# Will this change to a Trainium2 kernel pass its check?

The kernel runs 3 model parts in a row (ditxl, bertb, codegen350) on the 8 cores of one Trainium2 chip. It is written with Tile and Bass and kept as a source tree under src/, which a build step joins into one file. The check builds it, runs it in the instruction-level simulator with the race detector on, and compares the outputs with a reference. The source before the change passes.

## The change

~~~diff
--- a/src/bertb/ff.py
+++ b/src/bertb/ff.py
@@ -8,23 +8,25 @@
     t, s, pe, act = k.t, k.s, k.pe, k.act
     pe.wait_ge(s.rows_u, 16)
     pe.wait_ge(s.ro_act, 4)
+    at = lambda q, i: k.bank(UP[q])[:, c.L * i : c.L * i + c.L]
     for q in range(3):
-        out = k.bank(UP[q])[:, : PER * c.L]
+        for i in range(PER):
+            m = PER * q + i
+            pe.matmul(at(q, i), t.b_up[:], t.ident[: c.HC, m : m + 1].to_broadcast([c.HC, c.L]), start=i == 0, stop=False, skip_group_check=True)
+    for q in range(3):
         for i in range(PER):
             m = PER * q + i
             if m % 6 == 0:
                 n = c.WUP[m // 6]
                 w = (t.b_wup0, t.b_wup1, t.b_wup2, t.b_wup3)[m // 6]
                 pe.wait_ge(k.ring[n % RING], 16 * (n // RING + 1))
-            o = out[:, c.L * i : c.L * i + c.L]
-            pe.matmul(o, t.b_up[:], t.ident[: c.HC, m : m + 1].to_broadcast([c.HC, c.L]), start=True, stop=False)
             for j in range(c.KC):
                 if m == 0:
                     pe.wait_ge(s.bo_dve, 7 + j)
-                last = pe.matmul(o, w[:, j, 128 * (m % 6) : 128 * (m % 6) + 128], t.b_x1[:, j, :], start=False, stop=j == c.KC - 1)
+                last = pe.matmul(at(q, i), w[:, j, 128 * (m % 6) : 128 * (m % 6) + 128], t.b_x1[:, j, :], start=False, stop=j == c.KC - 1, skip_group_check=True)
         last.then_inc(s.bu_pe, 1)
         act.wait_ge(s.bu_pe, q + 1)
-        act.activation(t.b_hid[:, PER * q : PER * q + PER, :], out.rearrange("p (m l) -> p m l", l=c.L), ACT.Gelu_apprx_tanh).then_inc(s.bu_act, 1)
+        act.activation(t.b_hid[:, PER * q : PER * q + PER, :], k.bank(UP[q])[:, : PER * c.L].rearrange("p (m l) -> p m l", l=c.L), ACT.Gelu_apprx_tanh).then_inc(s.bu_act, 1)
 def residual(k):
     t, s, dve = k.t, k.s, k.dve
     dve.wait_ge(s.bo_dve, 12)
--- a/src/common/sems.py
+++ b/src/common/sems.py
@@ -1,6 +1,6 @@
 from src.common.stream import NAMES as STREAM
 DITXL = (
-    "rows_m rows_1 rows_d co_pe co_dve md_pe md_act md_dve md_h md_ha x_m1 x_m2 sd_pe sd_dve sd_act x_st ln_nm ln_ev ln_evd ln_tp qk_pe qk_act qk_dve own_pe own_dve "
+    "rows_m rows_1 rows_d co_pe co_dve md_pe md_act md_dve md_h md_ha x_m1 x_m2 sd_pe sd_dve sd_act x_st ln_nm ln_ev ln_evd ln_tp qk_pe qk_act qk_dve qv_pe qv_act qt_pe qt_act qt_dve own_pe own_dve "
     "x_mix0 x_mix1 op_pe op_dve op_act x_h2_00 x_h2_01 x_h2_02 x_h2_10 x_h2_11 x_h2_12 up_pe up_act dn_pe dn_dve "
     "x_ff_00 x_ff_01 x_ff_02 x_ff_10 x_ff_11 x_ff_12 rd_pe rd_dve "
     "ro_pe ro_act x_y0_0 x_y0_1"
--- a/src/ditxl/heads.py
+++ b/src/ditxl/heads.py
@@ -7,21 +7,19 @@
     return attn.Heads(c.NT, c.E, c.AUG, c.SCALE, (0, 2, 6), (4, 5), (t.d_qT0, t.d_qT1), (t.d_kT0, t.d_kT1), t.d_vA, t.d_pT, t.d_nmax, t.d_rec, t.d_mix, zero)
 def run(k):
     a, s, pe = heads(k), k.s, k.pe
-    tile = lambda i: (attn.s_tile(k, a, 0, i), attn.maximum(k, a, 0, i))
-    qkv.qk(k, 0, 0), qkv.empty_q(k, 0)
-    qkv.qk(k, 1, 0), qkv.empty_k(k, 0)
-    qkv.qk(k, 0, 1), qkv.empty_q(k, 1)
-    pe.wait_ge(s.qk_act, 1)
-    pe.wait_ge(s.qk_dve, 1)
-    tile(0), tile(1)
-    qkv.qk(k, 1, 1), qkv.empty_k(k, 1)
-    qkv.v(k, 0), qkv.empty_v(k, 0)
-    pe.wait_ge(s.qk_dve, 2)
-    tile(2)
-    qkv.v(k, 1), qkv.empty_v(k, 1)
-    for i in range(3, c.NT):
-        tile(i)
-    pe.wait_ge(s.qk_act, 4)
-    mod.second(k, 4)
-    attn.second_half(k, a)
+    qkv.tokens(k)
+    qkv.v(k, 0)
+    qkv.turn(k, 0)
+    qkv.v(k, 1)
+    qkv.turn(k, 1)
+    pe.wait_ge(s.qt_act, 1)
+    for i in range(c.NT):
+        if i < 3:
+            pe.wait_ge((s.qt_dve, s.qt_act, s.qt_dve)[i], (1, 2, 2)[i])
+        attn.s_tile(k, a, 0, i), attn.maximum(k, a, 0, i)
+    pe.wait_ge(s.qv_act, 2)
+    bank = a.o_banks[1]
+    attn.second_half(k, a, [
+        lambda: mod.second_sums(k, bank, 0, 18), lambda: mod.second_sums(k, bank, 18, 36), lambda: mod.second_rest(k, bank),
+        lambda: None, lambda: mod.second_rows(k, bank)])
 
--- a/src/ditxl/mod.py
+++ b/src/ditxl/mod.py
@@ -22,27 +22,34 @@
     k.dve.wait_ge(k.s.su_pool, IDENT + 1)
     for m in range(2):
         k.dve.reduce_sum(k.t.half16[:, m : m + 1], k.t.ident_f[:16, 8 * m : 8 * m + 8], axis=AX.X).then_inc(k.s.hf_dve, 1)
-def partial(k, bank, w, load, n, mine, rows, pe_at, dve_at):
+def sums(k, ps, w, blocks, load, first):
+    t, s, pe = k.t, k.s, k.pe
+    pe.wait_ge(k.ring[load % RING], 16 * (load // RING + 1))
+    pe.wait_ge(s.md_dve, 3)
+    for b in blocks:
+        pe.matmul(ps[:, b : b + 1], w[:, 128 * b : 128 * b + 128], t.d_silu[:, 0:1], start=first and b == blocks[0], stop=False, skip_group_check=True)
+def rest(k, ps, w, n, load, mine, pe_at):
     t, s, pe, dve = k.t, k.s, k.pe, k.dve
-    for i in (load, load + 1):
-        pe.wait_ge(k.ring[i % RING], 16 * (i // RING + 1))
-    pe.wait_ge(s.md_dve, 3)
-    ps = k.bank(bank)
+    pe.wait_ge(k.ring[load % RING], 16 * (load // RING + 1))
     for b in range(n):
-        for j in range(2):
-            last = pe.matmul(ps[:, b : b + 1], w[j][:, 128 * b : 128 * b + 128], t.d_silu[: w[j].shape[0], j : j + 1], start=j == 0, stop=j == 1)
+        last = pe.matmul(ps[:, b : b + 1], w[:, 128 * b : 128 * b + 128], t.d_silu[:16, 1:2], start=False, stop=True, skip_group_check=True)
     last.then_inc(s.md_pe, 1)
     dve.wait_ge(s.md_pe, pe_at + 1)
     dve.tensor_copy(mine[:], ps[:, :n]).then_inc(s.md_dve, 1)
+def rows(k, ps, n, mine, out, pe_at, dve_at):
+    t, s, pe, dve = k.t, k.s, k.pe, k.dve
     pe.wait_ge(s.md_dve, dve_at + 1)
     pe.wait_ge(s.su_pool, IDENT + 1)
     pe.matmul(ps[:n, :128], mine[:], t.ident_f[:], start=True, stop=True).then_inc(s.md_pe, 1)
     dve.wait_ge(s.md_pe, pe_at + 2)
-    dve.tensor_copy(rows[:], ps[:n, :128]).then_inc(s.md_dve, 1)
+    dve.tensor_copy(out[:], ps[:n, :128]).then_inc(s.md_dve, 1)
     k.pool.wait_ge(s.md_dve, dve_at + 2)
 def first(k, bank):
     t = k.t
-    partial(k, bank, (t.d_wm1, t.d_wm1b), c.WM1, c.M1, t.d_m1, t.d_m1r, 1, 3)
+    ps = k.bank(bank)
+    sums(k, ps, t.d_wm1, range(c.M1), c.WM1, True)
+    rest(k, ps, t.d_wm1b, c.M1, c.WM1 + 1, t.d_m1, 1)
+    rows(k, ps, c.M1, t.d_m1, t.d_m1r, 1, 3)
     exchange.gather(k, t.d_m1a[:].rearrange("q (f n) -> q f n", n=128), t.d_m1r[:], k.s.x_m1, "R (m f) n -> S (m R) f n", m=2)
 def first_total(k, bank):
     t, s, pe, dve = k.t, k.s, k.pe, k.dve
@@ -73,9 +80,13 @@
             act.activation(t.d_hT[:, j, :], t.d_xT[:, j, :], ACT.Identity, bias=sh, scale=sc).then_inc(s.md_ha, 1)
         else:
             dve.tensor_scalar(t.d_hT[:, j, :], t.d_xT[:, j, :], sc, sh, ALU.mult, ALU.add).then_inc(s.md_h, 1)
-def second(k, bank):
+def second_sums(k, bank, b0, b1):
+    sums(k, k.bank(bank), k.t.d_wm2, range(b0, b1), c.WM2, b0 == 0)
+def second_rest(k, bank):
+    rest(k, k.bank(bank), k.t.d_wm2b, c.M2, c.WM2 + 1, k.t.d_m2, 4)
+def second_rows(k, bank):
     t = k.t
-    partial(k, bank, (t.d_wm2, t.d_wm2b), c.WM2, c.M2, t.d_m2, t.d_m2r, 4, 7)
+    rows(k, k.bank(bank), c.M2, t.d_m2, t.d_m2r, 4, 7)
     exchange.gather(k, t.d_m2a[:], t.d_m2r[:], k.s.x_m2, "R b f -> S b R f")
 def second_total(k, bank):
     t, s, pe, dve = k.t, k.s, k.pe, k.dve
--- a/src/ditxl/plan.py
+++ b/src/ditxl/plan.py
@@ -20,6 +20,7 @@
 def early(at):
     x, at = run(at, ("d_x", [128, NT, D], BF, "load", "ln1"), ("d_xh", [128, 3, D], BF, "ln1", "ln1"))
     p, _ = run(x[0][3], ("d_pT", [128, 2, NT, T], BF, "attn", "attn"))
+    qk, _ = run(x[0][3], ("d_qk", [128, NT, 288], BF, "qkv", "qkv"))
     xt, at = run(at, ("d_xT", [128, KC, T], BF, "ln1", "ln1"), ("d_wm1", [128, 128 * M1], BF, "load", "ln1"), ("d_wm1b", [16, 128 * M1], BF, "load", "ln1"))
     w, _ = run(xt[0][3], ("d_wm2", [128, 128 * M2], BF, "qkv", "attn"), ("d_wm2b", [16, 128 * M2], BF, "qkv", "attn"))
     rest, at = run(
@@ -27,7 +28,7 @@
         ("d_hT", [128, KC, T], BF, "ln1", "qkv"), ("d_wqkv", [128, 3, KC, 144], BF, "load", "qkv"),
         *((f"d_{n}T{h}", [128, T], BF, "load", "attn") for n in "qk" for h in range(2)), ("d_vA", [128, NT, 2, E + 1], BF, "load", "attn"),
     )
-    return x + p + xt + w + rest, at
+    return x + p + qk + xt + w + rest, at
 def middle(at):
     return run(at, ("d_wo", [128, KC, D], BF, "load", "oproj"), ("d_wup", [128, KC, 576], BF, "load", "battn"), ("d_wdn", [128, 5, D], BF, "load", "nout"))
 def rows(at):
--- a/src/ditxl/qkv.py
+++ b/src/ditxl/qkv.py
@@ -1,8 +1,9 @@
 from src.common.kernel import ACT, ALU
 from src.common.stream import RING
 from src.ditxl import config as c
-QK_BANK = {(0, 0): 0, (1, 0): 2, (0, 1): 4, (1, 1): 6}
+TILE_BANK = (6, 7, 0, 1, 2, 3)
 V_BANK = (4, 5)
+TURN_BANK = ((6, 0), (2, 6))
 def fixed(k):
     t, s, pool = k.t, k.s, k.pool
     todo = [(t.d_vA[:, :, :, c.E : c.E + 1], 1.0)] + [(v[64:128, :], 0.0) for v in (t.d_qT0, t.d_kT0, t.d_qT1, t.d_kT1)]
@@ -12,46 +13,52 @@
         pool.wait_ge(s.su_fix, i)
         pool.memset(out, value).then_inc(s.su_fix, 1)
 FIXED = 7
-def qk(k, i, h):
+def tokens(k):
     t, s, pe = k.t, k.s, k.pe
-    load = c.WQ + i
-    pe.wait_ge(k.ring[load % RING], 16 * (load // RING + 1))
-    ps = k.bank(QK_BANK[i, h], 2)
+    for i in (c.WQ, c.WK):
+        pe.wait_ge(k.ring[i % RING], 16 * (i // RING + 1))
     for j in range(c.KC):
-        if (i, h) == (0, 0):
-            pe.wait_ge((s.md_h, s.md_h, s.md_ha)[j % 3], (2 * (j // 3) + 1, 2 * (j // 3) + 2, j // 3 + 1)[j % 3])
-        w = t.d_wqkv[:, i, j, c.E * h : c.E * h + c.E]
-        for a, n in ((0, 512), (512, 256)):
-            last = pe.matmul(ps[: c.E, a : a + n], w, t.d_hT[:, j, a : a + n], start=j == 0, stop=j == c.KC - 1)
-    last.then_inc(s.qk_pe, 1)
+        pe.wait_ge((s.md_h, s.md_h, s.md_ha)[j % 3], (2 * (j // 3) + 1, 2 * (j // 3) + 2, j // 3 + 1)[j % 3])
+        for n in range(c.NT):
+            last = pe.matmul(k.bank(TILE_BANK[n])[:, :288], t.d_hT[:, j, 128 * n : 128 * n + 128], t.d_wqkv[:, 0:2, j, :], start=j == 0, stop=j == c.KC - 1)
+            if j == c.KC - 1:
+                last.then_inc(s.qk_pe, 1)
+    for n in range(c.NT):
+        engine, done = ((k.act, s.qk_act), (k.dve, s.qk_dve))[n % 2]
+        engine.wait_ge(s.qk_pe, n + 1)
+        src = k.bank(TILE_BANK[n])[:, :288]
+        (engine.copy(t.d_qk[:, n, :], src) if engine is k.act else engine.tensor_copy(t.d_qk[:, n, :], src)).then_inc(done, 1)
 def v(k, u):
-    t, s, pe = k.t, k.s, k.pe
+    t, s, pe, act = k.t, k.s, k.pe, k.act
     if u == 0:
         pe.wait_ge(k.ring[c.WV % RING], 16 * (c.WV // RING + 1))
-        pe.wait_ge(s.qk_act, 2)
+        act.wait_ge(s.su_fix, FIXED)
     ps = k.bank(V_BANK[u])
     for i in range(3):
         for j in range(c.KC):
             n = 128 * (3 * u + i)
             last = pe.matmul(ps[:, 144 * i : 144 * i + 144], t.d_hT[:, j, n : n + 128], t.d_wqkv[:, 2, j, :], start=j == 0, stop=j == c.KC - 1)
-    last.then_inc(s.qk_pe, 1)
-def empty_q(k, h):
-    t, s, act = k.t, k.s, k.act
-    act.wait_ge(s.qk_pe, 2 * h + 1)
-    if h == 0:
-        act.wait_ge(s.su_fix, FIXED)
-    out = (t.d_qT0, t.d_qT1)[h][: c.E, :]
-    act.activation(out, k.bank(QK_BANK[0, h], 2)[: c.E, : c.T], ACT.Identity, bias=t.d_cols[: c.E, c.B_Q + h : c.B_Q + h + 1]).then_inc(s.qk_act, 1)
-def empty_k(k, h):
-    t, s, dve = k.t, k.s, k.dve
-    dve.wait_ge(s.qk_pe, 2 * h + 2)
+    last.then_inc(s.qv_pe, 1)
+    act.wait_ge(s.qv_pe, u + 1)
+    act.copy(t.d_vA[:, 3 * u : 3 * u + 3, :, : c.E], ps[:, :432].rearrange("p (i h e) -> p i h e", i=3, h=2)).then_inc(s.qv_act, 1)
+def turn(k, h):
+    t, s, pe, act, dve = k.t, k.s, k.pe, k.act, k.dve
+    pe.wait_ge(s.qk_act, 3)
+    pe.wait_ge(s.qk_dve, 3)
+    if h == 1:
+        pe.wait_ge(s.qt_act, 1)
+    for i in range(2):
+        ps = k.bank(TURN_BANK[h][i], 2)
+        for n in range(c.NT):
+            at = 144 * i + c.E * h
+            last = pe.matmul(ps[: c.E, 128 * n : 128 * n + 128], t.d_qk[:, n, at : at + c.E], t.ident[:], start=True, stop=True)
+        last.then_inc(s.qt_pe, 1)
+    q, kk = (t.d_qT0, t.d_qT1)[h], (t.d_kT0, t.d_kT1)[h]
+    col = lambda at: t.d_cols[: c.E, at + h : at + h + 1]
+    act.wait_ge(s.qt_pe, 2 * h + 1)
+    act.activation(q[: c.E, :], k.bank(TURN_BANK[h][0], 2)[: c.E, : c.T], ACT.Identity, bias=col(c.B_Q)).then_inc(s.qt_act, 1)
     if h == 0:
         dve.wait_ge(s.su_fix, FIXED)
-    out = (t.d_kT0, t.d_kT1)[h][: c.E, :]
-    dve.tensor_scalar(out, k.bank(QK_BANK[1, h], 2)[: c.E, : c.T], t.d_cols[: c.E, c.B_K + h : c.B_K + h + 1], None, ALU.add).then_inc(s.qk_dve, 1)
-def empty_v(k, u):
-    t, s, act = k.t, k.s, k.act
-    act.wait_ge(s.qk_pe, 5 + u)
-    ps = k.bank(V_BANK[u])[:, :432].rearrange("p (i h e) -> p i h e", i=3, h=2)
-    act.copy(t.d_vA[:, 3 * u : 3 * u + 3, :, : c.E], ps).then_inc(s.qk_act, 1)
+    dve.wait_ge(s.qt_pe, 2 * h + 2)
+    dve.tensor_scalar(kk[: c.E, :], k.bank(TURN_BANK[h][1], 2)[: c.E, : c.T], col(c.B_K), None, ALU.add).then_inc(s.qt_dve, 1)
 
~~~

## Review

The diff calls attn.second_half with a list of callbacks that issue mod.second_sums, second_rest and second_rows. Where are second_half, s_tile, maximum and the semaphores qk_act, qk_dve, qk_pe, md_dve and su_fix used in src/, and which files wait on them besides the changed ones?

~~~text
$ grep -rnE 'second_half|s_tile|def maximum|qk_act|qk_dve|qk_pe|su_fix|md_dve|mod\.second|qkv\.' src
src/ditxl/mod.py:13:    k.dve.tensor_copy(t.d_cc[:], ps).then_inc(s.md_dve, 1)
src/ditxl/mod.py:14:    k.act.wait_ge(s.md_dve, 1)
src/ditxl/mod.py:16:    k.dve.wait_ge(s.md_dve, 1)
src/ditxl/mod.py:17:    k.dve.tensor_scalar(t.d_half[:], t.d_cc[:], 0.5, None, ALU.mult).then_inc(s.md_dve, 1)
src/ditxl/mod.py:18:    k.dve.wait_ge(s.md_dve, 2)
src/ditxl/mod.py:20:    k.dve.scalar_tensor_tensor(t.d_silu[:], t.d_th[:], 1.0, t.d_half[:], ALU.add, ALU.mult).then_inc(s.md_dve, 1)
src/ditxl/mod.py:29:    pe.wait_ge(s.md_dve, 3)
src/ditxl/mod.py:36:    dve.tensor_copy(mine[:], ps[:, :n]).then_inc(s.md_dve, 1)
src/ditxl/mod.py:37:    pe.wait_ge(s.md_dve, dve_at + 1)
src/ditxl/mod.py:41:    dve.tensor_copy(rows[:], ps[:n, :128]).then_inc(s.md_dve, 1)
src/ditxl/mod.py:42:    k.pool.wait_ge(s.md_dve, dve_at + 2)
src/ditxl/mod.py:50:    pe.wait_ge(s.md_dve, 5)
src/ditxl/mod.py:60:    dve.tensor_add(t.d_sh1[:], v[:, :, 0], t.d_bm1[:, 0, :]).then_inc(s.md_dve, 1)
src/ditxl/mod.py:61:    dve.scalar_tensor_tensor(t.d_sc1[:], v[:, :, 1], 1.0, t.d_bm1[:, 1, :], ALU.add, ALU.add).then_inc(s.md_dve, 1)
src/ditxl/mod.py:64:    dve.wait_ge(s.md_dve, 7)
src/ditxl/mod.py:67:    act.wait_ge(s.md_dve, 7)
src/ditxl/mod.py:83:    pe.wait_ge(s.md_dve, 9)
src/ditxl/mod.py:90:    dve.tensor_add(t.d_mod[:].rearrange("p m f -> p (m f)"), k.bank(bank)[:, : c.M2], t.d_bm[:]).then_inc(s.md_dve, 1)
src/ditxl/mod.py:91:    dve.wait_ge(s.md_dve, 10)
src/ditxl/mod.py:92:    dve.tensor_mul(t.d_mbo[:], t.d_mod[:, 0, :], b[:, c.B_O : c.B_O + 9]).then_inc(s.md_dve, 1)
src/ditxl/mod.py:93:    dve.tensor_mul(t.d_mbd[:], t.d_mod[:, 3, :], b[:, c.B_DOWN : c.B_DOWN + 9]).then_inc(s.md_dve, 1)
src/ditxl/own.py:10:    dve.wait_ge(s.md_dve, 12)
src/ditxl/qkv.py:12:        pool.wait_ge(s.su_fix, i)
src/ditxl/qkv.py:13:        pool.memset(out, value).then_inc(s.su_fix, 1)
src/ditxl/qkv.py:26:    last.then_inc(s.qk_pe, 1)
src/ditxl/qkv.py:31:        pe.wait_ge(s.qk_act, 2)
src/ditxl/qkv.py:37:    last.then_inc(s.qk_pe, 1)
src/ditxl/qkv.py:40:    act.wait_ge(s.qk_pe, 2 * h + 1)
src/ditxl/qkv.py:42:        act.wait_ge(s.su_fix, FIXED)
src/ditxl/qkv.py:44:    act.activation(out, k.bank(QK_BANK[0, h], 2)[: c.E, : c.T], ACT.Identity, bias=t.d_cols[: c.E, c.B_Q + h : c.B_Q + h + 1]).then_inc(s.qk_act, 1)
src/ditxl/qkv.py:47:    dve.wait_ge(s.qk_pe, 2 * h + 2)
src/ditxl/qkv.py:49:        dve.wait_ge(s.su_fix, FIXED)
src/ditxl/qkv.py:51:    dve.tensor_scalar(out, k.bank(QK_BANK[1, h], 2)[: c.E, : c.T], t.d_cols[: c.E, c.B_K + h : c.B_K + h + 1], None, ALU.add).then_inc(s.qk_dve, 1)
src/ditxl/qkv.py:54:    act.wait_ge(s.qk_pe, 5 + u)
src/ditxl/qkv.py:56:    act.copy(t.d_vA[:, 3 * u : 3 * u + 3, :, : c.E], ps).then_inc(s.qk_act, 1)
src/ditxl/heads.py:10:    tile = lambda i: (attn.s_tile(k, a, 0, i), attn.maximum(k, a, 0, i))
src/ditxl/heads.py:11:    qkv.qk(k, 0, 0), qkv.empty_q(k, 0)
src/ditxl/heads.py:12:    qkv.qk(k, 1, 0), qkv.empty_k(k, 0)
src/ditxl/heads.py:13:    qkv.qk(k, 0, 1), qkv.empty_q(k, 1)
src/ditxl/heads.py:14:    pe.wait_ge(s.qk_act, 1)
(70 lines in all)
~~~

The grep showed waits on qk_act in src/ditxl/qkv.py and heads.py and the increment of qk_dve in qkv.py, but its 40 printed lines left out the definitions of s_tile and second_half; the diff names module attn. Which banks and semaphores do the score tiles and second half use?

~~~text
$ cat -n src/common/attn.py | sed -n '1,80p'
1	from src.common.kernel import ACT, ALU, AX
2	class Heads:
3	    def __init__(self, n, e, aug, scale, slots, o_banks, qT, kT, vA, pT, nmax, rec, mix, base):
4	        self.n, self.e, self.aug, self.scale, self.slots, self.o_banks = n, e, aug, scale, slots, o_banks
5	        self.qT, self.kT, self.vA, self.pT, self.nmax, self.rec, self.mix = qT, kT, vA, pT, nmax, rec, mix
6	        self.b = base
7	def slot(k, a, r):
8	    return k.bank(a.slots[r % 3], 2 if a.n > 4 else 1)
9	def spans(a):
10	    return [(x, min(512, 128 * a.n - x)) for x in range(0, 128 * a.n, 512)]
11	def s_tile(k, a, h, i):
12	    s, pe, n, b = k.s, k.pe, a.n, a.b
13	    if h == 0 and i >= 3:
14	        pe.wait_ge(s.at_max, b["max"] + i - 2)
15	    elif h == 1 and i == 0:
16	        pe.wait_ge(s.at_max, b["max"] + n - 1)
17	    elif h == 1 and i == 1:
18	        pe.wait_ge(s.at_row, b["row"] + 1)
19	    elif h == 1:
20	        pe.wait_ge(s.at_exp, b["exp"] + i - 1)
21	    r = i if h == 0 else n + 1 + 2 * i
22	    ps = slot(k, a, r)
23	    for x, w in spans(a):
24	        last = pe.matmul(ps[:, x : x + w], a.qT[h][:, 128 * i : 128 * i + 128], a.kT[h][:, x : x + w], start=True, stop=True)
25	    last.then_inc(s.at_pe, 1)
26	def maximum(k, a, h, i):
27	    s, dve, n = k.s, k.dve, a.n
28	    r = i if h == 0 else n + 1 + 2 * i
29	    dve.wait_ge(s.at_pe, a.b["pe"] + r + 1)
30	    dve.reduce_max(a.nmax[:, h * n + i : h * n + i + 1], slot(k, a, r)[:, : 128 * n], axis=AX.X, negate=True).then_inc(s.at_max, 1)
31	def row(k, a, h):
32	    s, pe, n, b = k.s, k.pe, a.n, a.b
33	    r = n if h == 0 else 3 * n + 1
34	    pe.wait_ge(s.at_max, b["max"] + n * (h + 1))
35	    if h == 1:
36	        pe.wait_ge(s.at_exp, b["exp"] + n - 1)
37	    ps = slot(k, a, r)
38	    for i in range(n):
39	        last = pe.matmul(ps[a.aug : a.aug + 1, 128 * i : 128 * i + 128], a.nmax[:, h * n + i : h * n + i + 1], k.t.ident[:], start=True, stop=True)
40	    last.then_inc(s.at_pe, 1)
41	def empty_row(k, a, h, engine):
42	    n = a.n
43	    r = n if h == 0 else 3 * n + 1
44	    engine.wait_ge(k.s.at_pe, a.b["pe"] + r + 1)
45	    out, ps = a.qT[h][a.aug : a.aug + 1, :], slot(k, a, r)[a.aug : a.aug + 1, : 128 * n]
46	    (engine.copy(out, ps) if engine is k.act else engine.tensor_copy(out, ps)).then_inc(k.s.at_row, 1)
47	def t_tile(k, a, h, i):
48	    s, pe, n, b = k.s, k.pe, a.n, a.b
49	    if i == 0:
50	        pe.wait_ge(s.at_row, b["row"] + h + 1)
51	    if h == 0:
52	        pe.wait_ge(s.at_max, b["max"] + n + i)
53	    elif i == 1:
54	        pe.wait_ge(s.at_exp, b["exp"] + n)
55	    elif i >= 3:
56	        pe.wait_ge(s.at_exp, b["exp"] + n + i - 2)
57	    r = n + 2 + 2 * i if h == 0 else 3 * n + 2 + i
58	    ps = slot(k, a, r)
59	    for x, w in spans(a):
60	        last = pe.matmul(ps[:, x : x + w], a.kT[h][:, 128 * i : 128 * i + 128], a.qT[h][:, x : x + w], start=True, stop=True)
61	    last.then_inc(s.at_pe, 1)
62	def exp(k, a, h, i):
63	    s, act, n = k.s, k.act, a.n
64	    r = n + 2 + 2 * i if h == 0 else 3 * n + 2 + i
65	    act.wait_ge(s.at_pe, a.b["pe"] + r + 1)
66	    act.activation(a.pT[:, h, i, :], slot(k, a, r)[:, : 128 * n], ACT.Exp, scale=a.scale).then_inc(s.at_exp, 1)
67	def pv(k, a, h, i):
68	    s, pe, n = k.s, k.pe, a.n
69	    pe.wait_ge(s.at_exp, a.b["exp"] + h * n + i + 1)
70	    w = a.e + 1
71	    o = k.bank(a.o_banks[h])
72	    for j in range(n):
73	        last = pe.matmul(o[:, w * j : w * j + w], a.pT[:, h, i, 128 * j : 128 * j + 128], a.vA[:, i, h, :w], start=i == 0 and j == 0, stop=i == n - 1, skip_group_check=True)
74	    if i == n - 1:
75	        last.then_inc(s.at_pv, 1)
76	def finish(k, a, h):
77	    s, dve, n, w = k.s, k.dve, a.n, a.e + 1
78	    o = k.bank(a.o_banks[h])[:, : n * w].rearrange("p (j w) -> p j w", w=w)
79	    dve.wait_ge(s.at_pv, a.b["pv"] + h + 1)
80	    if h == 1:
~~~

The grep printed no line of second_half, so its body is still unseen in src/common/attn.py. What does the rest of the file show about filler callbacks, the output banks and their first writes?

~~~text
$ cat -n src/common/attn.py | sed -n '81,130p'
81	        dve.wait_ge(s.at_mix, a.b["mix"] + 2)
82	    dve.reciprocal(a.rec[:], o[:, :, a.e : a.e + 1]).then_inc(s.at_mix, 1)
83	    dve.wait_ge(s.at_mix, a.b["mix"] + 2 * h + 1)
84	    dve.tensor_mul(a.mix[:, :, a.e * h : a.e * h + a.e], o[:, :, : a.e], a.rec[:].to_broadcast([128, n, a.e])).then_inc(s.at_mix, 1)
85	def second_half(k, a, fill=()):
86	    n, fill = a.n, iter(fill)
87	    more = lambda: next(fill, lambda: None)()
88	    row(k, a, 0)
89	    empty_row(k, a, 0, k.act)
90	    for i in range(n):
91	        s_tile(k, a, 1, i)
92	        maximum(k, a, 1, i)
93	        more()
94	        t_tile(k, a, 0, i)
95	        exp(k, a, 0, i)
96	        more()
97	        if i:
98	            pv(k, a, 0, i - 1)
99	    row(k, a, 1)
100	    empty_row(k, a, 1, k.dve)
101	    pv(k, a, 0, n - 1)
102	    finish(k, a, 0)
103	    for i in range(n):
104	        t_tile(k, a, 1, i)
105	        exp(k, a, 1, i)
106	        more()
107	        if i:
108	            pv(k, a, 1, i - 1)
109	    pv(k, a, 1, n - 1)
110	    finish(k, a, 1)
~~~

src/common/attn.py lines 85-110 run the five callbacks between score tiles, and pv line 73 starts head 1 in o_banks[1]. Hazards to settle: bank 5 reuse by the modulation sums, bytes of d_qk, bank reuse in tokens and turn, cyclic waits, and early bias writes into the UP banks of src/bertb/ff.py. Which banks and counts do the src/bertb lines give?

~~~text
$ grep -rnE 'bank\(|BANK|^UP|^[A-Z]+ = |bo_dve|bo_pe|ro_act|rows_u|b_up' src/bertb
src/bertb/ff.py:5:UP, DOWN, STATS = (1, 2, 3), (4, 5), (6, 7)
src/bertb/ff.py:6:PER = c.HC // 3
src/bertb/ff.py:9:    pe.wait_ge(s.rows_u, 16)
src/bertb/ff.py:10:    pe.wait_ge(s.ro_act, 4)
src/bertb/ff.py:12:        out = k.bank(UP[q])[:, : PER * c.L]
src/bertb/ff.py:20:            pe.matmul(o, t.b_up[:], t.ident[: c.HC, m : m + 1].to_broadcast([c.HC, c.L]), start=True, stop=False)
src/bertb/ff.py:23:                    pe.wait_ge(s.bo_dve, 7 + j)
src/bertb/ff.py:30:    dve.wait_ge(s.bo_dve, 12)
src/bertb/ff.py:40:            out = k.bank(DOWN[f // 3])[:, c.L * (f % 3) : c.L * (f % 3) + c.L]
src/bertb/ff.py:50:        out = k.bank(DOWN[g])[:, : 3 * c.L].rearrange("p (f l) -> p f l", l=c.L)
src/bertb/config.py:3:AUG = 64
src/bertb/config.py:4:SCALE = 0.125
src/bertb/config.py:5:EPS = 1e-5
src/bertb/config.py:6:HC = 24
src/bertb/plan.py:6:    return run(at, ("b_rows", [ROWS, 128], BF, "load", "qkv"), ("b_cols", [128, ROWS], F32, "qkv", "cout"), ("b_up", [HC, 128], BF, "load", "bup"))
src/bertb/plan.py:7:UP, DN = [128, KC, 768], [128, 6, D]
src/bertb/load.py:10:        (c.C_UP, "codegen350_b_up", 4), (c.C_DOWN, "codegen350_b_down", 8),
src/bertb/load.py:13:    sp.dma_start(t.b_up[:], k.ins["bertb_b_up"].rearrange("(n p) -> n p", p=128)).then_inc(k.s.rows_u, 16)
src/bertb/qkv.py:6:BANKS = (0, 4, 5)
src/bertb/qkv.py:12:    ps = k.bank(bank, dt=BF)[:, : c.ROWS]
src/bertb/qkv.py:39:            ps = k.bank(BANKS[i])[:, : c.T]
src/bertb/qkv.py:48:    ps = [k.bank(b)[:, : c.T] for b in BANKS]
src/bertb/qkv.py:64:    ps = k.bank(BANKS[2], dt=BF)[:, : c.T]
src/bertb/heads.py:5:BASE = dict(pe=4 * N + 2, max=2 * N, row=2, exp=2 * N, pv=2, mix=4)
src/bertb/heads.py:8:    a = attn.Heads(c.NT, c.E, c.AUG, c.SCALE, qkv.BANKS, (6, 7), (t.b_qT0, t.b_qT1), (t.b_kT0, t.b_kT1), t.b_vA, t.b_pT, t.b_nmax, t.b_rec, t.b_mix, BASE)
src/bertb/out.py:4:BANK = 0
src/bertb/out.py:8:    ps = k.bank(BANK, dt=BF)[: c.L, : c.D]
src/bertb/oproj.py:11:    dve.tensor_tensor(t.b_xb[:], t.d_y[:, 0, : c.KC, :], t.b_cols[:, c.B_O : c.B_O + 6].unsqueeze(2).to_broadcast([128, c.KC, c.L]), ALU.add).then_inc(s.bo_dve, 1)
src/bertb/oproj.py:17:    ps = k.bank(TURN, dt=BF)[:, : c.KC * c.L].rearrange("p (f l) -> p f l", l=c.L)
src/bertb/oproj.py:21:    last.then_inc(s.bo_pe, 1)
src/bertb/oproj.py:22:    dve.wait_ge(s.bo_pe, 1)
src/bertb/oproj.py:23:    dve.tensor_tensor(t.b_mT[:], ps, t.b_cols[:, c.B_V : c.B_V + 6].unsqueeze(2).to_broadcast([128, c.KC, c.L]), ALU.add).then_inc(s.bo_dve, 1)
src/bertb/oproj.py:25:    pe.wait_ge(s.bo_dve, 2)
src/bertb/oproj.py:27:        out = k.bank(GROUP[g])[:, : 3 * c.L]
src/bertb/oproj.py:32:        last.then_inc(s.bo_pe, 1)
src/bertb/oproj.py:33:        dve.wait_ge(s.bo_pe, 2 + g)
src/bertb/oproj.py:35:        dve.tensor_tensor(t.b_r[:, f, :], out.rearrange("p (f l) -> p f l", l=c.L), t.b_xb[:, f, :], ALU.add).then_inc(s.bo_dve, 1)
src/bertb/oproj.py:38:    m = Norm(t.b_r[:], t.b_rb[:], t.b_c[:], t.b_sq[:], t.b_rstd[:], t.b_t[:], t.eps5[:], c.D, STATS, (s.bo_pe, s.bo_dve, s.bo_act), {"pe": 3, "dve": 2, "act": 0})
~~~

The order in which the stages are issued decides what stands ahead of heads.run and ff on each engine. Where are they issued in src/main.py?

~~~text
$ cat -n src/main.py | sed -n '1,60p'
1	from concourse import mybir
2	from src.common.kernel import Kernel
3	from src.common.sems import NAMES
4	from src.plan import PLAN
5	from src.schedule import program
6	ALL = ("core_a", "core_b", "hbm")
7	def input_shard_spec():
8	    spec = {}
9	    for n in ("q", "k", "v"):
10	        spec["ditxl_w_" + n] = (None, ALL)
11	        spec["codegen350_w_" + n] = (None, ALL)
12	    spec["ditxl_cond"], spec["ditxl_w_mod"] = (None, ALL), (ALL, None)
13	    for n in ("q", "k"):
14	        spec["ditxl_b_" + n] = (ALL,)
15	    for layer in ("ditxl", "codegen350"):
16	        spec[layer + "_w_up"] = (None, ALL)
17	        spec[layer + "_b_up"] = (ALL,)
18	        spec[layer + "_w_down"] = (ALL, None)
19	    spec["codegen350_w_o"] = (ALL, None)
20	    spec["codegen350_k_past"] = (None, ALL, None, None)
21	    spec["codegen350_v_past"] = (None, ALL, None, None)
22	    return spec
23	def tile_stack_ditxl_bertb_codegen350_kernel(tc, ins, outs):
24	    nc = tc.nc
25	    with nc.psum_tensor("banks", [128, 4096], mybir.dt.float32) as psum:
26	        k = Kernel(tc, ins, outs, NAMES, PLAN, psum)
27	        program(k)
~~~

src/main.py line 27 hands over to program in src/schedule.py. The banks are UP = (1, 2, 3) in ff.py; the numbers of TURN, GROUP and STATS in oproj.py were not printed. What order of stages does src/schedule.py set around heads.run and the second totals?

~~~text
$ cat -n src/schedule.py | sed -n '1,60p'
1	from concourse import mybir
2	from src.bertb import ff, qkv as bqkv
3	from src.bertb import heads as bheads
4	from src.bertb import oproj as boproj
5	from src.bertb import out as bout
6	from src.codegen350 import ff as cff
7	from src.codegen350 import keys, rot, scores
8	from src.codegen350 import qkv as cqkv
9	from src import stream_order as stream
10	from src.plan import LAST
11	from src.common import exchange, setup
12	from src.ditxl import columns, down, heads, ln1, load, mod, oproj, out, own, qkv, stats, up
13	BF = mybir.dt.bfloat16
14	def start(k):
15	    k.act.preload_act_table_set("exp_and_others")
16	    setup.constants(k)
17	    qkv.fixed(k)
18	    load.early_rows(k)
19	    mod.sender_sums(k)
20	    stats.own(k, 6)
21	    mod.silu(k, 7)
22	    k.act.preload_act_table_set("natural_log_exp_and_others")
23	    mod.first(k, 7)
24	    columns.columns(k, 4)
25	    columns.second_biases(k)
26	    stats.columns(k, 6)
27	    for j in range(7):
28	        if j < 6:
29	            ln1.scale(k, j), ln1.turn(k, j)
30	        if j:
31	            ln1.empty(k, j - 1)
32	        if j == 2:
33	            mod.first_total(k, 7)
34	    mod.apply_first(k)
35	def ditxl(k):
36	    heads.run(k)
37	    mod.second_total(k, 0)
38	    oproj.send_mix(k)
39	    own.own_rows(k, 2)
40	    bqkv.columns(k, 6)
41	    for u in range(2):
42	        oproj.project(k, u)
43	        oproj.ln2(k, u)
44	        oproj.send_h2(k, u)
45	    for p in range(3):
46	        up.up(k, 0, p)
47	    down.residual(k, 0)
48	    down.down(k, 0, 0, 7)
49	    down.total(k, 0, 0), bqkv.hand_over(k, 0)
50	    down.down(k, 0, 7, 9)
51	    down.total(k, 0, 1), bqkv.hand_over(k, 1)
52	    up.up(k, 1, 0)
53	    down.total(k, 0, 2)
54	    up.up(k, 1, 1)
55	def bertb(k):
56	    bqkv.fixed(k)
57	    boproj.residual(k)
58	    bqkv.products(k), bqkv.empty(k)
59	    bheads.run(k, lambda: up.up(k, 1, 2), [lambda m=m: down.down(k, 1, m, m + 1) for m in range(9)])
60	    boproj.send_mix(k, 8)
~~~

Still open are the loads of d_wm2 and d_wm2b, which src/ditxl/mod.py reads inside second_half and which the plan places one after the other from d_xT's start on. Which waits in src/ditxl/load.py precede the loads into those bytes, and do they name qk_act, qk_dve, md_ha or md_h counts that the change alters?

~~~text
$ cat -n src/ditxl/load.py | sed -n '1,60p'
1	from src.common.stream import issue, issue_by_rank
2	from src.ditxl import config as c
3	def early_rows(k):
4	    t, act, g = k.t, k.act, lambda n: k.ins["ditxl_" + n]
5	    act.wait_ge(k.s.su_pool, 1)
6	    act.dma_start(t.d_cond[0:1, :], g("cond")[:, 0:128]).then_inc(k.s.rows_m, 16)
7	    act.dma_start(t.d_cond[1:2, :16], g("cond")[:, 128:144]).then_inc(k.s.rows_m, 16)
8	    act.dma_start(t.d_bm1[:], g("b_mod")[0 : 2 * c.D].rearrange("(m p k) -> p m k", m=2, k=c.KC)).then_inc(k.s.rows_1, 16)
9	def rows(k):
10	    t, sp, g = k.t, k.sp, lambda n: k.ins["ditxl_" + n]
11	    sp.wait_ge(k.s.su_pool, 2)
12	    r = t.d_rows
13	    whole = lambda at, v, n: sp.dma_start(r[at : at + n, :], v.rearrange("(n p) -> n p", p=128)).then_inc(k.s.rows_d, 16)
14	    for i, n in ((c.B_Q, "q"), (c.B_K, "k")):
15	        sp.dma_start(r[i : i + 2, : c.E], g("b_" + n).rearrange("(h e) -> h e", e=c.E)).then_inc(k.s.rows_d, 16)
16	    whole(c.B_MOD, g("b_mod")[2 * c.D :], 36)
17	    whole(c.B_V, g("b_v"), 9)
18	    whole(c.B_O, g("b_o"), 9)
19	    whole(c.B_DOWN, g("b_down"), 9)
20	    whole(c.B_UP, g("b_up")[0:512], 4)
21	    sp.dma_start(r[c.B_UP + 4 : c.B_UP + 5, :64], g("b_up")[512:576].rearrange("(n p) -> n p", p=64)).then_inc(k.s.rows_d, 16)
22	ROW_DMAS = 8
23	def first(k):
24	    t, g = k.t, lambda n: k.ins["ditxl_" + n]
25	    x, xr = g("x").rearrange("(p j) d -> p j d", j=c.NT), g("x").rearrange("(h r l) d -> r h l d", h=2, r=8)
26	    wm, one = g("w_mod"), 128 * c.M1
27	    issue_by_rank(k, c.XO, 2, lambda r: [(t.d_xo[c.L * h : c.L * (h + 1), :], xr[r, h]) for h in range(2)])
28	    issue(k, c.WM1, [(t.d_wm1[:], wm[0:128, :one]), (t.d_wm1b[:], wm[128:144, :one])])
29	    issue(k, c.X, [(t.d_x[:, j, :], x[:, j, :]) for j in range(c.NT)])
30	    issue(k, c.WQ, [(t.d_wqkv[:, i], g("w_" + n).rearrange("(p k) n -> p k n", k=c.KC)) for i, n in enumerate("qkv")])
31	def second(k):
32	    t, g = k.t, lambda n: k.ins["ditxl_" + n]
33	    kp = lambda w: w.rearrange("(k p) n -> p k n", p=128)
34	    wm, one = g("w_mod"), 128 * c.M1
35	    k.sp.wait_ge(k.s.md_h, 6)
36	    k.sp.wait_ge(k.s.md_ha, 3)
37	    issue(k, c.WM2, [(t.d_wm2[:], wm[0:128, one:]), (t.d_wm2b[:], wm[128:144, one:])])
38	    wo, wdn = kp(g("w_o")), g("w_down")
39	    issue(k, c.WO, [(t.d_wo[:, :5, :], wo[:, :5, :]), (t.d_wo[:, 5:, :], wo[:, 5:, :]), (t.d_wup[:], kp(g("w_up"))),
40	                    (t.d_wdn[:, :4, :], kp(wdn[0:512, :])), (t.d_wdn[:64, 4, :], wdn[512:576, :])])
~~~

The diff adds d_qk with run at x[0][3], the same start as d_pT, and life qkv to qkv. Which tiles does src/ditxl/plan.py place at that start and with which lifetimes?

~~~text
$ cat -n src/ditxl/plan.py | sed -n '1,60p'
1	from concourse import mybir
2	from src.common.arena import run
3	from src.ditxl.config import D, E, KC, L, M1, M2, NT, ROWS, T
4	BF, F32 = mybir.dt.bfloat16, mybir.dt.float32
5	def columns(at):
6	    col = [128, KC]
7	    return run(
8	        at,
9	        ("d_rows", [ROWS, 128], BF, "load", "ln1"), ("d_cols", [128, ROWS], F32, "ln1", "nout"), ("d_bm", [128, M2], F32, "ln1", "attn"),
10	        ("d_bm1", [128, 2, KC], BF, "load", "ln1"), ("d_cond", [2, 128], BF, "load", "ln1"), ("d_cc", [128, 2], F32, "ln1", "ln1"),
11	        ("d_th", [128, 2], F32, "ln1", "ln1"), ("d_half", [128, 2], F32, "ln1", "ln1"), ("d_silu", [128, 2], BF, "ln1", "attn"),
12	        ("d_m1", [128, M1], F32, "ln1", "ln1"), ("d_m1r", [M1, 128], F32, "ln1", "ln1"),
13	        ("d_sh1", col, F32, "ln1", "qkv"), ("d_sc1", col, F32, "ln1", "qkv"),
14	        ("d_m2", [128, M2], F32, "qkv", "attn"), ("d_m2r", [M2, 128], F32, "qkv", "attn"),
15	        ("d_mod", [128, 4, KC], F32, "attn", "nout"), ("d_mbo", col, F32, "attn", "oproj"), ("d_mbd", col, F32, "attn", "nout"),
16	        ("d_st", [2 * L, 3, 6], F32, "ln1", "ln1"), ("d_mv", [2 * L, 2], F32, "ln1", "ln1"), ("d_sr", [2, 2 * L], F32, "ln1", "ln1"),
17	        ("d_sra", [2, 2, 8, L], F32, "load", "ln1"), ("d_mc", [128, NT, 2], F32, "ln1", "ln1"), ("d_rs", [128, NT], F32, "ln1", "ln1"),
18	        ("d_nmax", [128, 2 * NT], BF, "attn", "attn"), ("d_rec", [128, NT, 1], F32, "attn", "attn"),
19	    )
20	def early(at):
21	    x, at = run(at, ("d_x", [128, NT, D], BF, "load", "ln1"), ("d_xh", [128, 3, D], BF, "ln1", "ln1"))
22	    p, _ = run(x[0][3], ("d_pT", [128, 2, NT, T], BF, "attn", "attn"))
23	    xt, at = run(at, ("d_xT", [128, KC, T], BF, "ln1", "ln1"), ("d_wm1", [128, 128 * M1], BF, "load", "ln1"), ("d_wm1b", [16, 128 * M1], BF, "load", "ln1"))
24	    w, _ = run(xt[0][3], ("d_wm2", [128, 128 * M2], BF, "qkv", "attn"), ("d_wm2b", [16, 128 * M2], BF, "qkv", "attn"))
25	    rest, at = run(
26	        at,
27	        ("d_hT", [128, KC, T], BF, "ln1", "qkv"), ("d_wqkv", [128, 3, KC, 144], BF, "load", "qkv"),
28	        *((f"d_{n}T{h}", [128, T], BF, "load", "attn") for n in "qk" for h in range(2)), ("d_vA", [128, NT, 2, E + 1], BF, "load", "attn"),
29	    )
30	    return x + p + xt + w + rest, at
31	def middle(at):
32	    return run(at, ("d_wo", [128, KC, D], BF, "load", "oproj"), ("d_wup", [128, KC, 576], BF, "load", "battn"), ("d_wdn", [128, 5, D], BF, "load", "nout"))
33	def rows(at):
34	    ch, f = [128, 2, KC, L], "oproj"
35	    first, mid = run(
36	        at,
37	        ("d_mix", [128, NT, 144], BF, "attn", "attn"), ("d_mr", [L, 2, 8, 144], BF, "load", f), ("d_xo", [2 * L, D], BF, "load", f),
38	        ("d_xb", ch, F32, "attn", f), ("d_mT", ch, BF, f, f), ("d_rb", ch, BF, f, f), ("d_c", ch, BF, f, f),
39	        ("d_sq", ch, BF, f, f), ("d_rstd", [128, 2, L], F32, f, f), ("d_t", ch, BF, f, f),
40	    )
41	    blocks, _ = run(mid, ("d_m1a", [16, D], F32, "load", "ln1"), ("d_m2a", [M2, 8, 128], F32, "load", "attn"))
42	    last, end = run(
43	        mid,
44	        ("d_h2", ch, BF, f, "upn"), ("d_out", [L, 2, D], BF, "upn", "nout"), ("d_r", ch, F32, f, "nout"), ("d_y", ch, BF, "dnc", "boproj"),
45	    )
46	    return first + blocks + last, end
47	def ff(at):
48	    return run(
49	        at,
50	        ("d_h2a", [128, 2, 8, KC, L], BF, "oproj", "battn"), ("d_hid", [128, 5, 384], BF, "upc", "dnn"),
51	        ("d_part", [128, 8, KC, L], BF, "dnc", "nout"), ("d_pr", [128, 2, 8, KC, L], BF, "oproj", "nout"),
52	    )
~~~

The readings show d_qk and d_pT share a start, with lives qkv and attn, and load.second waits md_h 6 and md_ha 3. schedule.py shows bertb after ditxl. The old counts qk_pe 6, qk_act 4 and qk_dve 2 gain new meanings: does src/stream_order.py wait for them?

~~~text
$ grep -rnE '\bqk_(pe|act|dve)\b|s\.at_(pv|row|exp|max)|TURN|GROUP|STATS|bup|ro_act|heads\.run|second_half|RING|pT\b.*(first|early)|skip_group' src/stream_order.py
15:    wait(s.at_pv, 2)
~~~

The question on outside waiters of qk_pe, qk_act and qk_dve also needs the complete tree, since the first grep was cut at 40 of 70 lines. Which lines in src/ name these three semaphores outside src/ditxl/qkv.py, and which lines set oproj's TURN, GROUP and STATS banks and the ro_act increments?

~~~text
$ grep -rnE '^[^d]*[^t]s\.qk_(act|dve|pe), |TURN.*=|GROUP.*=.*\(|ro_act|at_exp, [0-9]|at_pv, [0-9]' src
src/ditxl/own.py:5:    pe.wait_ge(s.at_exp, 2 * c.NT)
src/ditxl/qkv.py:26:    last.then_inc(s.qk_pe, 1)
src/ditxl/qkv.py:31:        pe.wait_ge(s.qk_act, 2)
src/ditxl/qkv.py:37:    last.then_inc(s.qk_pe, 1)
src/ditxl/qkv.py:40:    act.wait_ge(s.qk_pe, 2 * h + 1)
src/ditxl/qkv.py:54:    act.wait_ge(s.qk_pe, 5 + u)
src/ditxl/heads.py:14:    pe.wait_ge(s.qk_act, 1)
src/ditxl/heads.py:15:    pe.wait_ge(s.qk_dve, 1)
src/ditxl/heads.py:19:    pe.wait_ge(s.qk_dve, 2)
src/ditxl/heads.py:24:    pe.wait_ge(s.qk_act, 4)
src/ditxl/out.py:14:        act.copy(t.d_out[:, u, 128 * f0 : 128 * (f0 + n)], ps[:, : 128 * n]).then_inc(s.ro_act, 1)
src/ditxl/out.py:16:    k.pool.wait_ge(s.ro_act, 2 * u + 2)
src/ditxl/oproj.py:7:TURN = (0, 4)
src/ditxl/oproj.py:8:GROUP = ((1, 2, 3), (5, 0, 4))
src/ditxl/oproj.py:18:    ps = k.bank(TURN[u], dt=BF)[:, : c.KC * c.L].rearrange("p (f l) -> p f l", l=c.L)
src/common/attn.py:66:    act.activation(a.pT[:, h, i, :], slot(k, a, r)[:, : 128 * n], ACT.Exp, scale=a.scale).then_inc(s.at_exp, 1)
src/common/attn.py:75:        last.then_inc(s.at_pv, 1)
src/common/sems.py:6:    "ro_pe ro_act x_y0_0 x_y0_1"
src/stream_order.py:15:    wait(s.at_pv, 2)
src/bertb/ff.py:10:    pe.wait_ge(s.ro_act, 4)
src/bertb/oproj.py:6:TURN, GROUP, STATS = 0, (4, 5), (6, 7)
src/bertb/oproj.py:17:    ps = k.bank(TURN, dt=BF)[:, : c.KC * c.L].rearrange("p (f l) -> p f l", l=c.L)
src/codegen350/scores.py:5:S, TURN, SELF, ROW, SP, DEN, OUT = 0, 4, 5, 6, 7, 1, 2
src/codegen350/scores.py:17:    tp = k.bank(TURN, dt=BF)[: c.B, :256].rearrange("b (h n) -> b h n", h=2)
~~~

src/stream_order.py printed at_pv only, so it names no qk count; oproj.py has TURN, GROUP and STATS on banks 0, 4, 5, 6, 7, and ff.up uses 1, 2, 3. The pool of tokens banks 6, 7, 0 to 3 is now written after md_h 1. Which banks does ln1.py use, and who empties them?

~~~text
$ cat -n src/ditxl/ln1.py | sed -n '1,60p'
1	from src.common.kernel import ALU, BF
2	from src.common.stream import RING
3	from src.ditxl import config as c
4	def scale(k, j):
5	    t, s, dve = k.t, k.s, k.dve
6	    i = c.X + j
7	    dve.wait_ge(k.ring[i % RING], 16 * (i // RING + 1))
8	    if j == 0:
9	        dve.wait_ge(s.sd_act, 2)
10	    if j >= 3:
11	        dve.wait_ge(s.ln_tp, j - 2)
12	    dve.tensor_scalar(t.d_xh[:, j % 3, :], t.d_x[:, j, :], t.d_mc[:, j, 0:1], t.d_rs[:, j : j + 1], ALU.subtract, ALU.mult).then_inc(s.ln_nm, 1)
13	def turn(k, j):
14	    t, s, pe = k.t, k.s, k.pe
15	    pe.wait_ge(s.ln_nm, j + 1)
16	    if j >= 2:
17	        pe.wait_ge(s.ln_ev, j - 1)
18	        pe.wait_ge(s.ln_evd, j - 1)
19	    slot, xh = k.bank(3 * (j % 2), 3), t.d_xh[:, j % 3, :].rearrange("n (p f) -> n p f", f=c.KC)
20	    for f in range(c.KC):
21	        last = pe.matmul(slot[:, 128 * f : 128 * f + 128], xh[:, :, f], t.ident[:], start=True, stop=True)
22	    last.then_inc(s.ln_tp, 1)
23	def empty(k, j):
24	    t, s, act, dve = k.t, k.s, k.act, k.dve
25	    slot = k.bank(3 * (j % 2), 3)[:, : 128 * c.KC].rearrange("p (f n) -> p f n", n=128)
26	    out = t.d_xT[:, :, 128 * j : 128 * j + 128]
27	    act.wait_ge(s.ln_tp, j + 1)
28	    act.copy(out[:, 0:4, :], slot[:, 0:4, :])
29	    act.copy(out[:, 8, :], slot[:, 8, :]).then_inc(s.ln_ev, 1)
30	    dve.wait_ge(s.ln_tp, j + 1)
31	    dve.tensor_copy(out[:, 4:8, :], slot[:, 4:8, :]).then_inc(s.ln_evd, 1)
~~~

ln1.py uses banks 0 to 5 and its last tiles are emptied by ACT and DVE under ln_ev and ln_evd; banks 6 and 7 are not in it. Still open are banks 2 and 3, which ff now writes before bo_dve 7. What does src/schedule.py place between boproj.send_mix and the BERT feed-forward, and does Codegen work stand between?

~~~text
$ cat -n src/schedule.py | sed -n '58,110p'
58	    bqkv.products(k), bqkv.empty(k)
59	    bheads.run(k, lambda: up.up(k, 1, 2), [lambda m=m: down.down(k, 1, m, m + 1) for m in range(9)])
60	    boproj.send_mix(k, 8)
61	    k.pe.wait_ge(k.s.at_mix, 8)
62	    for r in range(4):
63	        keys.turn(k, r)
64	    rot.ranks(k), rot.masks(k)
65	    keys.turned(k, k.pe, 4)
66	    boproj.project(k), boproj.ln(k)
67	    down.residual(k, 1)
68	    for p in range(3):
69	        down.total(k, 1, p)
70	    out.rows(k, 0), out.rows(k, 1)
71	    ff.up(k), ff.residual(k)
72	    for r in range(4, 8):
73	        keys.turn(k, r)
74	    ff.down(k)
75	    keys.turned(k, k.pe, 8)
76	    ff.ln(k)
77	    cqkv.hand_over(k)
78	    bout.rows(k)
79	    rot.rotation(k, 1)
80	    k.pe.wait_ge(k.s.br_act, 1)
81	    k.pe.wait_ge(k.s.bd_act, 5)
82	    for r in range(8, 12):
83	        keys.turn(k, r)
84	def codegen350(k):
85	    cqkv.zero(k)
86	    keys.turned(k, k.pe, 12)
87	    cqkv.ln(k)
88	    k.pe.wait_ge(k.s.cr_dve, rot.ROT)
89	    cqkv.products(k)
90	    scores.scores(k), scores.maximum(k)
91	    cff.up(k)
92	    scores.exps(k)
93	    cff.gelu(k)
94	    scores.values(k)
95	    cff.share(k), cff.finish(k)
96	def program(k):
97	    tc, nc, s, t = k.tc, k.nc, k.s, k.t
98	    k.y0, k.y1 = nc.dram_tensor("y0_rows", [768, 1152], BF), nc.dram_tensor("y1_rows", [384, 768], BF)
99	    def store(*pairs):
100	        for arm in tc.SwitchCoreId([mybir.EngineType.SP], n=128):
101	            if arm.logical % 8 == 0:
102	                for out, src in pairs:
103	                    nc.sync.dma_start(out, src)
104	    with tc.tile_critical(name="ditxl_bertb"):
105	        stream.before_codegen(k)
106	        start(k)
107	        ditxl(k)
108	        bertb(k)
109	        exchange.wait_rank0(k.sp, [s.x_y0_0, s.x_y0_1], 2, s.sent0, s.own0)
110	    store((k.outs[0][:, :], k.y0[:, :]))
~~~

In schedule.py keys.turn 0-3, project, the three down.total parts and out.rows stand ahead of ff.up; keys.turned(pe, 4) and ro_act 4 stand ahead of the bias writes. The banks of down.total and out.rows were not printed, nor was the body of apply_first beyond the diff, and those stay weighed as likely safe. Does the changed kernel pass?

## Verdict

1. The change computes Q and K token-major into d_qk, transposes them, moves the second modulation into attention's fills, and writes BERT's up biases first.
2. Memory: the line added to plan.py puts d_qk (6*288*2 = 3456 bytes) at the start of d_x and d_pT (lines 21-22). d_x lives from load to ln1, d_qk in qkv, d_pT in attn; exp (attn.py 65) follows PE work issued after the turns.
3. Token banks 6, 7, 0-3: ln1.py 15-31 uses banks 0-5. Those banks are emptied into d_xT, the input of md_h 1, under ln_ev and ln_evd; apply_first's wait was not read, likely covers it.
4. Turn banks: qk_act 3 and qk_dve 3 cover all six copies; qt_act 1 frees 6, 7. Score slots 0, 2, 6 wait qt_dve 1, qt_act 2, qt_dve 2. ACT and PE orders form no cycle.
5. Bank 5, the weightiest risk: qv_act 2 precedes the sums. One start, then start=False across columns, is the pattern of pv line 73. The rows copy precedes maximum(1, 3) on DVE, and row(1) waits the twelfth maximum before pv(1, 0). Head 0 uses bank 4.
6. Counts: md_pe and md_dve keep their order. load.py 35-37 needs md_h 6 and md_ha 3, met before attention, so the fill waits end.
7. BERT banks 1-3: ro_act 4 follows down.total and out.rows (schedule.py 68-71); boproj uses 0, 4-7. Exact banks of down.total remain unread. The 3D right operand of 288 columns is likely accepted; its check was not read.

Forecast: passes.

## The check

~~~text
tile_stack_ditxl_bertb_codegen350.py: 42 modules, 1686 lines
Relative error of output 0 in the simulator: 2.491e-03
Relative error of output 1 in the simulator: 5.704e-03
Relative error of output 2 in the simulator: 7.358e-03
1 passed
~~~

## What the pass rests on

The check passed with errors 2.491e-03, 5.704e-03 and 7.358e-03, so no hazard left open fired. The printed lines show TURN_BANK[1][1] = 6 and score slot 6 of tile 2, so K of head 1 is turned through the banks that tile 2 overwrites. Does the race detector report those banks once PE stops waiting for qt_dve 2?

Before score tile 2 of head 0, heads.py makes PE wait for qt_dve 2, the increment of the DVE tensor_scalar that empties K of head 1 from banks 6 and 7. Tile 2 writes slot 6, the same two banks. With the count lowered to 1, only DVE's first emptying is covered; tile 1's qt_act 2 covers ACT's read of banks 2 and 3. The waits on at_max begin at tile 3, so PE may overwrite banks 6 and 7 while DVE still reads them.

~~~diff
--- a/src/ditxl/heads.py
+++ b/src/ditxl/heads.py
@@ -15,7 +15,7 @@
     pe.wait_ge(s.qt_act, 1)
     for i in range(c.NT):
         if i < 3:
-            pe.wait_ge((s.qt_dve, s.qt_act, s.qt_dve)[i], (1, 2, 2)[i])
+            pe.wait_ge((s.qt_dve, s.qt_act, s.qt_dve)[i], (1, 2, 1)[i])
         attn.s_tile(k, a, 0, i), attn.maximum(k, a, 0, i)
     pe.wait_ge(s.qv_act, 2)
     bank = a.o_banks[1]
~~~

Data race: the detector should stop with RaceCondition on PSUM banks 6 and 7, between PE's matmul of score tile 2 and DVE's tensor_scalar into d_kT1.

~~~text
tile_stack_ditxl_bertb_codegen350.py: 42 modules, 1686 lines
E   concourse.bass_interp.WorkerRaceCondition: Worker process crashed during simulation: 1 (exit code 1), 2 (exit code 1), 3 (exit code 1), 4 (exit code 1), 5 (exit code 1), 6 (exit code 1), 7 (exit code 1), 8 (exit code 1)
E   Worker 1 raised bass_rust.PsumBankConflict: PSUM bank conflict (core 0): PE WRITE(banks) and the earlier DVE READ(banks) both use PSUM bank 6, partitions 0-31, and nothing orders them: the earlier instruction is DVE instruction #41 and engine PE is only synchronized with DVE instructions through #40. Two engines may not access one 2048-byte PSUM bank within the same 32-partition quadrant at the same time, reads included and whether or not their bytes overlap (here partitions 0-71 on DVE and 0-127 on PE): the bank is one single-ported RAM per partition and the hardware does not arbitrate. On trn2 the NEFF runs to completion and NRT reports TRAINIUM_NC_ERROR_TYPE_PSUM_COLLISION (NRT_EXEC_COMPLETED_WITH_ERR, code 1004), a colliding read can return corrupted data and a colliding Activation or DVE write is mostly dropped; measured for every pairing of a PE write, an Activation read or write and a DVE read or write in one block, clean across quadrants and across banks. Order the two with a semaphore wait, or put them on different banks. (neuron-cc's scheduler fences such pairs, in a pa
E   Prior Instruction I-1972 : DVE TensorScalarPtr wait:S[qt_pe]>=4 out=[dt.bfloat16@timed_kernel/d_kT1_154_set:[[768, 72], [1, 768]]] in=[dt.float32@banks_set+3072:[[4096, 72], [1, 768]], dt.float32@timed_kernel/d_cols_101_set+71:[[72, 72], [1, 1]]] op0=AluOpType.add reverse0=False op1=AluOpType.bypass reverse1=False apply_transpose=False is_tensor_scalar_addr=False is_scalar_tensor_tensor=False is_tensor_tensor_scan=False negate_second_output=False  update:S[qt_dve]++1 layer=timed_kernel
E   Current Instruction I-1985 :  PE Matmult wait:S[qt_dve]>=1 out=[dt.float32@banks_set+3072:[[4096, 128], [1, 512]]] in=[dt.bfloat16@timed_kernel/d_kT0_153_set:[[768, 128], [1, 512]], dt.bfloat16@timed_kernel/d_qT0_151_set+256:[[768, 128], [1, 128]]] start_tensor_calc=True stop_tensor_calc=True tile_size=(128, 128) tile_position=(0, 0)  layer=timed_kernel
E   Prior READ AP: PhysicalAccessPattern(ap=[[4096, 72], [1, 768]], offset=3072, dtype=dt.float32, dynamic_ap_info=None, memref='banks', memsetref='banks_set', shape_register=None, bass_ap=None)
E   Current WRITE AP: PhysicalAccessPattern(ap=[[4096, 128], [1, 512]], offset=3072, dtype=dt.float32, dynamic_ap_info=None, memref='banks', memsetref='banks_set', shape_register=None, bass_ap=None)
E   Prior Instruction Traceback:
E     File "test_sim_stack_ditxl_bertb_codegen350.py", line 1161, in test_tile_stack_ditxl_bertb_codegen350
E       _rtest()
E     File "test_sim_stack_ditxl_bertb_codegen350.py", line 867, in test_tile_stack_ditxl_bertb_codegen350
E       _ret = tile_stack_ditxl_bertb_codegen350_kernel(tc, ins, outs)
E     File "src/main.py:27, in tile_stack_ditxl_bertb_codegen350_kernel
E       schedule__program(k)
E     File "src/schedule.py:107, in schedule__program
E       schedule__ditxl(k)
E     File "src/schedule.py:36, in schedule__ditxl
E       ditxl_heads__run(k)
E     File "src/ditxl/heads.py:14, in ditxl_heads__run
E       ditxl_qkv__turn(k, 1)
E     File "src/ditxl/qkv.py:63, in ditxl_qkv__turn
E       dve.tensor_scalar(kk[: ditxl_config__E, :], k.bank(ditxl_qkv__TURN_BANK[h][1], 2)[: ditxl_config__E, : ditxl_config__T], col(ditxl_config__B_K), None, common_kernel__ALU.add).then_inc(s.qt_dve, 1)
E   Current Instruction Traceback:
E     File "test_sim_stack_ditxl_bertb_codegen350.py", line 1161, in test_tile_stack_ditxl_bertb_codegen350
E       _rtest()
E     File "test_sim_stack_ditxl_bertb_codegen350.py", line 867, in test_tile_stack_ditxl_bertb_codegen350
E       _ret = tile_stack_ditxl_bertb_codegen350_kernel(tc, ins, outs)
E     File "src/main.py:27, in tile_stack_ditxl_bertb_codegen350_kernel
E       schedule__program(k)
E     File "src/schedule.py:107, in schedule__program
E       schedule__ditxl(k)
E     File "src/schedule.py:36, in schedule__ditxl
E       ditxl_heads__run(k)
E     File "src/ditxl/heads.py:19, in ditxl_heads__run
E       common_attn__s_tile(k, a, 0, i), common_attn__maximum(k, a, 0, i)
E     File "src/common/attn.py:24, in common_attn__s_tile
E       last = pe.matmul(ps[:, x : x + w], a.qT[h][:, 128 * i : 128 * i + 128], a.kT[h][:, x : x + w], start=True, stop=True)
E   (The other workers' errors are in this exception's `raised`, and on stderr.)
1 failed
~~~

## Why

In the changed kernel, qkv.turn transposes K of head 1 into banks 6 and 7, and DVE's second tensor_scalar empties them into d_kT1, raising qt_dve to 2. Score tile 2 of head 0 writes the same banks, and heads.py makes PE wait for qt_dve 2 first. That kernel passed. With the count lowered to 1, Worker 1 raised PsumBankConflict on bank 6, between PE's matmul and that tensor_scalar. The runs isolate only this wait; the d_qk placement, the modulation sums in bank 5 and BERT's early bias writes were not tested separately.

The forecast for the lowered count named the right two instructions but only RaceCondition, where Worker 1 raised PsumBankConflict.

Before and after the change, score tile 2 held with PE waiting for DVE's emptying of head 1's K from banks 6 and 7; in the changed kernel it failed with the count one lower.

Read before the verdict: src/common/attn.py:1-80, src/common/attn.py:81-130, src/main.py:1-60, src/schedule.py:1-60, src/ditxl/load.py:1-60, src/ditxl/plan.py:1-60, src/ditxl/ln1.py:1-60, src/schedule.py:58-110.
